# Will this change to a Trainium2 kernel pass its check?

The kernel runs 3 model parts in a row (tinystar, lstm, stablelm) on the 8 cores of one Trainium2 chip. It is written with Tile and Bass and kept as a source tree under src/, which a build step joins into one file. The check builds it, runs it in the instruction-level simulator with the race detector on, and compares the outputs with a reference. The source before the change passes.

## The change

~~~diff
--- a/src/common/norm.py
+++ b/src/common/norm.py
@@ -1,17 +1,25 @@
 from contextlib import nullcontext
 from src.common import moves
-from src.common.types import Act, Alu
+from src.common.types import BF16, Act, Alu
+STATS = 6
+def features(t):
+    n = 2 * (t.shape[-1] - STATS)
+    wide = t.bitcast(BF16)
+    return wide[:, 0:n] if len(t.shape) == 2 else wide[:, :, 0:n]
+def beside(t):
+    n = t.shape[-1] - STATS
+    return t[:, n:] if len(t.shape) == 2 else t[:, :, n:]
 def stats(s, chunks, p, eps):
     for i, x in enumerate(chunks):
         s.dve.mark(s.lanes.nc.vector.bn_stats(p.st[:, i, :], x))
-    finish_stats(s, p, eps)
-def finish_stats(s, p, eps):
+    finish_stats(s, p, eps, p.st)
+def finish_stats(s, p, eps, t, view=None):
     nc = s.lanes.nc
     s.dve.wait_self()
-    s.dve.mark(nc.vector.bn_aggr(p.mv[:], p.st[:]))
+    s.dve.mark(nc.vector.bn_aggr(p.mv[:], t[:] if view is None else view))
     s.dve.wait_self()
     s.dve.mark(nc.vector.tensor_scalar(p.rstd[:], p.mv[:, 1:2], eps, None, Alu.add))
-    s.hand(s.dve, p.rstd, p.st, p.mv)
+    s.hand(s.dve, p.rstd, t, p.mv)
 def power(lanes, c, p, send=None):
     with lanes.tc.issue_after(send.ins) if send is not None else nullcontext():
         lanes.nc.gpsimd.tensor_tensor(p.rstd[:], p.rstd[:], c.minus_half[:], Alu.pow)
--- a/src/duet.py
+++ b/src/duet.py
@@ -35,13 +35,16 @@
             for n in steps:
                 project.rows(s, self.arena, self.c, self.ls, n, 7, s.act)
         return piece
+    def rows_beside(self, s):
+        project.rows(s, self.arena, self.c, self.ls, 1, 7, s.dve)
     def first_rows(self, n):
         def piece(s):
-            project.rows(s, self.arena, self.c, self.ls, n, 7, s.dve)
+            if n == 0:
+                project.rows(s, self.arena, self.c, self.ls, n, 7, s.dve)
             project.first_rows(s, self.arena, self.ls, n, 6)
         return piece
-    def statistics(self, s):
-        heads.statistics(s, self.sl)
+    def turned(self, s):
+        heads.turned(s, self.arena, self.c, self.sl)
     def own_columns(self, s):
         load.own_input(s, self.c, self.sl, self.own)
     def qkv(self, part):
@@ -74,19 +77,19 @@
             (self.second_drive, self.pump(3), self.drive(1, low), self.turn(6)),
             (self.drive(1, high), self.own_inputs, self.columns, self.pump(2), self.first_rows(0), self.drive(2, low), self.turn(2), self.decode.prepare),
             (self.first_rows(1), self.pump(2, behind=True), self.drive(2, high), self.turn(4)),
-            (self.statistics, self.drive(3, low + high)),
-            (self.own_columns, self.pump(2), self.qkv(0), self.qkv(1), self.rotate),
-            (self.pump(4), self.queries, self.own_rows(2, 3), self.scores(0), self.rows(0)),
-            (self.pump(4), self.own_rows(4, 5), self.scores(1), self.scores(2), self.rows(1), self.weigh(0), self.weigh(1), self.rows(2), self.spread(0), self.spread(1)),
-            (self.scores(3), self.rows(3), self.weigh(2), self.weigh(3), self.qkv(2), self.mixed(0), self.mixed(1), self.spread(2),
-             self.taken(0), self.finished(0), self.spread(3), self.own_rows(6), self.mixed(2), self.mixed(3)),
+            (self.turned, self.qkv(0), self.qkv(1), self.rotate),
+            (self.own_columns, self.pump(4), self.queries, self.drive(3, low + high), self.scores(0), self.rows(0), self.own_rows(2)),
+            (self.pump(4), self.scores(1), self.scores(2), self.rows(1), self.weigh(0), self.weigh(1), self.rows(2), self.spread(0), self.spread(1),
+             self.own_rows(3)),
+            (self.pump(2), self.scores(3), self.rows(3), self.weigh(2), self.weigh(3), self.mixed(0), self.spread(2), self.spread(3), self.own_rows(4)),
+            (self.qkv(2), self.mixed(1), self.taken(0), self.finished(0), self.own_rows(5, 6), self.mixed(2), self.mixed(3)),
         )
     def sends(self):
         ls, sl, out = self.ls, self.sl, self.outputs
-        first = lambda cores, *rows: [lambda: self.exchange.to_first(*(out.rows(ls, i) for i in rows), kept=[out.tokens(ls, *cores)])]
-        steps = [first((0, 1)), first((2, 3)), [lambda: self.exchange.gather(sl.x[:], ls.first[:])], first((4,)), first((5,), 0), first((6,)),
-                 first((7,), 1) + [lambda: out.store_rows(0)]]
-        return steps + [[out.store_tokens, lambda: out.store_rows(1)]]
+        first = lambda n, *rows: [lambda: self.exchange.to_first(*(out.rows(ls, i) for i in rows), kept=[out.tokens(ls, n)])]
+        store = lambda *ns: [lambda: out.store_tokens(*ns)]
+        return (first(0), first(1), [lambda: self.exchange.gather(sl.x[:], ls.first[:])], first(2) + store(0, 1), first(3), first(4, 0) + store(2, 3),
+                first(5) + [lambda: out.store_rows(0)], store(4, 5))
     def run(self, outputs):
         self.outputs = outputs
         lanes, arena, c, ls, sl = self.lanes, self.arena, self.c, self.ls, self.sl
@@ -97,11 +100,13 @@
             load.small(s, self.ins, sl, self.vectors)
             self.keys.turn(s, 6)
         for n, (pieces, sends) in enumerate(zip(self.pieces(), self.sends())):
-            steps.run(lanes, arena, c, ls, n, self.exchange, pieces, sends)
-            if n == 3:
+            steps.run(lanes, arena, c, ls, n, self.exchange, pieces, sends, self.rows_beside if n == 2 else None)
+            if n == 2:
+                with Section(lanes, "statistics") as s:
+                    heads.statistics(s, sl)
                 norm.power(lanes, c, sl, self.exchange.cc.last_trigger)
                 with Section(lanes, "centre") as s:
-                    heads.turned(s, arena, c, sl)
+                    heads.centre(s, sl)
         with Section(lanes, "mix") as s:
             self.taken(1)(s)
             self.finished(1)(s)
@@ -110,11 +115,11 @@
             self.exchange.gather(sl.mixall[half][:].rearrange("p r u b -> p r (u b)"), sl.mixt[half][:].rearrange("p u b -> p (u b)"))
         output.run(lanes, arena, sl, 0)
         output.run(lanes, arena, sl, 1)
-        rows = [outputs.rows(ls, i) for i in (2, 3)]
+        rows = [outputs.rows(ls, i) for i in (1, 2, 3)]
         last = [(sl.y2all[half][part], sl.y2[half][part], lambda r, half=half, part=part: sl.y2all[half][part, r, :], range(8))
                 for half, part in enumerate((slice(0, 64), slice(64, 128)))]
-        self.exchange.to_first(rows[0], last[0], rows[1], last[1], settle=ls.y0[:])
-        for i in (2, 3):
+        self.exchange.to_first(*rows, *last, settle=ls.y0[:])
+        for i in (1, 2, 3):
             outputs.store_rows(i)
         for half in range(2):
             outputs.store_last(sl.y2all[half], half)
--- a/src/lstm/plan.py
+++ b/src/lstm/plan.py
@@ -1,4 +1,5 @@
 from src.common.types import BF16, F32, P
+from src.common.norm import STATS
 from src.lstm.config import AHEAD, FT, HID, KT, PER, SEQS, STEPS
 class Plan:
     def inputs(self, n, k):
@@ -31,5 +32,5 @@
         self.h0 = [keys.take(f"ls_h0{i}", [SEQS, HID // 2], BF16) for i in range(2)]
         late = arena.region("ring", skip=62 * 1024)
         self.c0 = late.take("ls_c0", [SEQS, P], BF16)
-        self.first = late.take("ls_first", [P, P], BF16)
+        self.first = late.take("ls_first", [P, P // 2 + STATS], F32)
 
--- a/src/lstm/project.py
+++ b/src/lstm/project.py
@@ -1,5 +1,6 @@
 import concourse.bass as bass
 from src.common import moves
+from src.common.norm import beside, features
 from src.common.types import P
 from src.lstm.config import AHEAD, FT, KT, PER, SEQS
 FIRST = (slice(0, SEQS), slice(SEQS, P))
@@ -31,7 +32,10 @@
     ps = arena.bank(bank)[part, 0:P]
     s.claim(s.pe, bank, ("rows", n))
     n = s.pe.mark(nc.tensor.matmul(ps, lhsT=p.natural[:, 0:part.stop - part.start], rhs=p.y1[0][:, n, :], start=True, stop=True))
-    s.give(bank, s.dve, moves.copy_after(s, s.dve, p.first[part, :], ps, (s.pe, n)))
+    out = p.first[part, :]
+    s.give(bank, s.dve, moves.copy_after(s, s.dve, features(out), ps, (s.pe, n)))
+    s.dve.wait_self()
+    s.dve.mark(nc.vector.bn_stats(beside(out), features(out)))
     s.hand(s.pe, p.y1[0])
     s.done(s.pe, p.natural, arena.pairs[bank // 2])
     s.hand(s.dve, p.first)
--- a/src/lstm/steps.py
+++ b/src/lstm/steps.py
@@ -1,29 +1,31 @@
 from src.common.order import Section
 from src.common.warm import warm
 from src.lstm import cell
-def run(lanes, arena, c, p, n, exchange, pieces, after):
+from src.lstm.config import OUT
+def run(lanes, arena, c, p, n, exchange, pieces, after, beside=None):
     i, t = divmod(n, 2)
     with Section(lanes, f"step{n}") as s:
         s.early(s.pe, arena.pairs[i % 2])
         s.early(s.act, p.gate, p.prod, arena.pairs[i % 2])
         s.early(s.dve, p.gate, p.prod, *p.cell, p.send[t])
+        state = p.state[n - 1] if n else p.h0t
         if n == 0:
             for q in cell.ORDER:
-                cell.back(s, arena, p, 0, 0, q, p.h0t)
+                cell.back(s, arena, p, 0, 0, q, state)
             warm(s, arena, 4, c.ident[:], p.w_back[:, 0, :], 8)
             s.done(s.pe, c.ident)
-            def add(q):
+        def add(q):
+            if q == OUT and beside:
+                beside(s)
+            if n == 0:
                 cell.drive(s, arena, c, p, 0, (q,), (0,))
                 return s.pe.n
-            state = p.h0t
-        else:
-            state = p.state[n - 1]
-            add = lambda q: s.pe.mark(cell.back(s, arena, p, i, t, q, state))
+            return s.pe.mark(cell.back(s, arena, p, i, t, q, state))
         cell.advance(s, arena, p, i, t, add)
         s.give(p.w_back.name, s.pe)
-        s.done(s.pe, p.w_back, arena.pairs[i % 2])
-        s.done(s.pe, state)
+        s.done(s.pe, p.w_back, state, arena.pairs[i % 2])
         s.sp.wait(s.dve, s.dve.n)
+        lanes.nc.sync.nop()
         for piece in pieces:
             piece(s)
     exchange.gather(p.state[n][:], p.send[t][:])
--- a/src/outputs.py
+++ b/src/outputs.py
@@ -1,20 +1,24 @@
 from src.common.types import BF16, P
 from src.lstm.config import SEQS, STEPS
 from src.tinystar.config import D
+TOKENS = ((0, 1), (2, 3), (4,), (5,), (6,), (7,))
 class Outputs:
     def __init__(self, nc, outs, pid):
         self.nc, self.outs, self.pid = nc, outs, pid
-        self.y0 = nc.dram_tensor("y0all", [P, 8, D], BF16)
+        self.y0 = {cores: nc.dram_tensor(f"y0all{cores[0]}", [P, len(cores), D], BF16) for cores in TOKENS}
         self.y1 = [nc.dram_tensor(f"y1all{i}", [SEQS, 2, 8 * P], BF16) for i in range(STEPS // 2)]
     def buffers(self):
-        return [self.y0[:, :, :], *(t[:, :, :] for t in self.y1)]
-    def tokens(self, ls, *cores):
-        return self.y0[:, cores[0]:cores[-1] + 1, :], ls.y0[:], lambda r: self.y0[:, r, :], cores
+        return [t[:, :, :] for t in (*self.y0.values(), *self.y1)]
+    def tokens(self, ls, n):
+        cores = TOKENS[n]
+        return self.y0[cores][:, :, :], ls.y0[:], lambda r: self.y0[cores][:, r - cores[0], :], cores
     def rows(self, ls, i):
         return self.y1[i][:, :, :], ls.y1[i][:], lambda r: self.y1[i][:, :, r * P:(r + 1) * P], range(8)
-    def store_tokens(self):
-        self.nc.sync.dma_start(out=self.outs[0].rearrange("(i c) d -> i c d", c=8), in_=self.y0[:, :, :], max_dma_last_dim=512,
-                               cond=self.pid < 1)
+    def store_tokens(self, *ns):
+        for n in ns:
+            cores = TOKENS[n]
+            rows = self.outs[0].rearrange("(i c) d -> i c d", c=8)[:, cores[0]:cores[-1] + 1, :]
+            self.nc.sync.dma_start(out=rows, in_=self.y0[cores][:, :, :], max_dma_last_dim=512, cond=self.pid < 1)
     def store_rows(self, i):
         for t in range(2):
             first = (2 * i + t) * SEQS
--- a/src/schedule.py
+++ b/src/schedule.py
@@ -33,7 +33,7 @@
         for load in loads:
             load.over(slots[slot])
     return [*first, *second[:3], w_back, w_in, h0a, h0b, b_in, w_own, *second[3:], c0, *values[:2], *keys[:12], *w_q, *keys[12:15], *w_v, *w_k,
-            keys[15], *values[2:12], *w_o, *values[12:]]
+            keys[15], *values[2:8], *values[10:12], *w_o, *values[8:10], *values[12:]]
 def run(tc, ins, outs):
     nc = tc.nc
     arena, lanes = Arena(nc), Lanes(tc, DMAS)
--- a/src/stablelm/heads.py
+++ b/src/stablelm/heads.py
@@ -4,17 +4,17 @@
 TURNED = (range(0, 5), range(5, 8))
 def twice(h):
     return (*TURNED[h], *(8 + k for k in TURNED[h]))
-def halves(p):
-    x = p.x[:].rearrange("b r n -> b (r n)")
-    return [x[:, h * 512:(h + 1) * 512] for h in range(2)]
 def statistics(s, p):
-    norm.stats(s, halves(p), p, EPS)
-    s.hand(s.dve, p.x)
+    norm.finish_stats(s, p, EPS, p.x, norm.beside(p.x[:]))
+def centre(s, p):
+    out, x = p.xn[:].rearrange("p (r n) -> p r n", n=P), norm.features(p.x[:])
+    for h in range(2):
+        norm.centre(s, out[:, 4 * h:4 * h + 4], x[:, 4 * h:4 * h + 4], p)
+    s.done(s.dve, p.mv, p.rstd, p.xn, p.x)
 def turned(s, arena, c, p):
-    ready = [norm.centre(s, p.xn[:, h * 512:(h + 1) * 512], x, p) for h, x in enumerate(halves(p))]
-    s.done(s.dve, p.mv, p.rstd, p.xn, p.x)
     for h, lane in enumerate((s.dve, s.act)):
-        n = norm.turn(s, c, 6 + h, arena.bank16(6 + h), [p.xn[:, k * P:(k + 1) * P] for k in TURNED[h]], max(ready))
+        s.claim(s.pe, 6 + h)
+        n = moves.turn(s, c, arena.bank16(6 + h), [p.xn[:, k * P:(k + 1) * P] for k in TURNED[h]])
         lane.wait(s.pe, n)
         scaled(s, lane, arena, p, h)
     s.done(s.pe, p.xn, c.ident, arena.pairs[3])
--- a/src/stablelm/load.py
+++ b/src/stablelm/load.py
@@ -1,4 +1,5 @@
 import concourse.bass as bass
+from src.common import norm
 from src.common.stream import Load, split
 from src.common.types import P, Alu
 from src.stablelm.config import CHUNK, E, GROUPS, KT, OWN, PER
@@ -38,6 +39,6 @@
     halves = (slice(0, KT // 2), slice(KT // 2, KT))
     return [[Load(t, *split(t[:, ks], view(name, ks), 4)) for ks in halves] for t, name in zip((*p.w, p.w_o), "qkvo")]
 def own_input(s, c, p, lane):
-    src = p.x[:].rearrange("b (q r) n -> b q (r n)", r=2)[:, bass.ds(c.pid % 4, 1), :]
-    s.load(lane, p.xown[:], src.rearrange("b q n -> b (q n)"), p.xown, p.x)
+    src = norm.features(p.x[:]).rearrange("b (q r) n -> b q r n", r=2)[:, bass.ds(c.pid % 4, 1)]
+    s.load(lane, p.xown[:].rearrange("b (r n) -> b r n", r=2), src.rearrange("b q r n -> b (q r) n"), p.xown, p.x)
 
--- a/src/stablelm/plan.py
+++ b/src/stablelm/plan.py
@@ -1,4 +1,5 @@
 from src.common.types import BF16, F32, P
+from src.common.norm import STATS
 from src.stablelm.config import BATCH, CHUNK, GROUPS, HALF, HEADS, KT, OWN, PER, ROT, RUN
 KB = 1024
 VALUES = (("ring", 45 * KB), ("ring", 18 * KB), ("ring", 27 * KB), ("ring", 36 * KB), ("raw", 0), ("ring", 0), ("keys", 0), ("keys", 8 * KB))
@@ -22,9 +23,8 @@
         places = [(name, skip + at) for name, skip in VALUES for at in (0, 4 * KB)]
         self.values = [arena.region(name, skip=skip).take(f"sl_v{i}", [P, CHUNK, RUN], BF16) for i, (name, skip) in enumerate(places)]
         early = arena.region("act")
-        self.x = early.take("sl_x", [P, 8, P], BF16)
+        self.x = early.take("sl_x", [P, 8, P // 2 + STATS], F32)
         self.xown = early.take("sl_xown", [P, OWN], BF16)
-        self.st = early.take("sl_st", [P, 2, 6], F32)
         self.mv = early.take("sl_mv", [P, 2], F32)
         self.rstd = early.take("sl_rstd", [P, 1], F32)
         self.stat = early.take("sl_stat", [P, 8, GROUPS], F32)
--- a/src/tinystar/ffn.py
+++ b/src/tinystar/ffn.py
@@ -43,7 +43,7 @@
     awake(4)
     s.pe.wait(s.dve, s.dve.n)
     awake(2)
-    norm.finish_stats(s, p, EPS)
+    norm.finish_stats(s, p, EPS, p.st)
     s.pe.wait(s.dve, s.dve.n)
     awake(2)
 def up(s, arena, p, l, weights, side, counts):
~~~

## Review

The diff changes src/duet.py most: the pieces of steps 3 to 7, the sends, and the place of heads.turned and heads.centre. Which pieces do steps 0 to 4 hold before the change, and how are pump, turn and drive built?

~~~text
$ cat -n src/duet.py | sed -n '1,78p'
1	from src.common import norm
2	from src.common.order import Section
3	from src.common.types import Act
4	from src.common.warm import warm
5	from src.lstm import cell, project, start, steps
6	from src.stablelm import attend, heads, load, output
7	class Duet:
8	    def __init__(self, lanes, arena, c, ls, sl, keys, stream, exchange, ins, vectors):
9	        self.lanes, self.arena, self.c, self.ls, self.sl, self.stream, self.exchange = lanes, arena, c, ls, sl, stream, exchange
10	        self.keys, self.decode = keys, attend.Decode(lanes.nc, arena, c, sl)
11	        self.own, self.vectors, self.ins = lanes.dma(), vectors, ins
12	    def turn(self, n):
13	        return lambda s: self.keys.turn(s, n)
14	    def pump(self, n, behind=False):
15	        def piece(s):
16	            if behind:
17	                s.sp.wait(s.dve, s.dve.n)
18	            self.stream.pump(s, n)
19	        return piece
20	    def drive(self, i, quarters, step=(0, 1)):
21	        return lambda s: cell.drive(s, self.arena, self.c, self.ls, i, quarters, step)
22	    def second_drive(self, s):
23	        self.drive(0, range(4), (1,))(s)
24	    def columns(self, s):
25	        load.columns(s, self.arena, self.c, self.sl, 4)
26	    def warm(self, n):
27	        def piece(s):
28	            warm(s, self.arena, 5, self.c.ident[:], self.ls.w_back[:, 0, :], n)
29	            s.done(s.pe, self.c.ident)
30	        return piece
31	    def own_inputs(self, s):
32	        project.own_columns(s, self.c, self.ls, s.dve)
33	    def own_rows(self, *steps):
34	        def piece(s):
35	            for n in steps:
36	                project.rows(s, self.arena, self.c, self.ls, n, 7, s.act)
37	        return piece
38	    def first_rows(self, n):
39	        def piece(s):
40	            project.rows(s, self.arena, self.c, self.ls, n, 7, s.dve)
41	            project.first_rows(s, self.arena, self.ls, n, 6)
42	        return piece
43	    def statistics(self, s):
44	        heads.statistics(s, self.sl)
45	    def own_columns(self, s):
46	        load.own_input(s, self.c, self.sl, self.own)
47	    def qkv(self, part):
48	        return lambda s: heads.project(s, self.arena, self.c, self.sl, part)
49	    def rotate(self, s):
50	        heads.rotate(s, self.sl)
51	    def queries(self, s):
52	        heads.spread(s, self.arena, self.c, self.sl, self.decode)
53	    def scores(self, g):
54	        return lambda s: self.decode.scores(s, g)
55	    def rows(self, *groups):
56	        return lambda s: self.decode.rows(s, *groups)
57	    def weigh(self, g):
58	        return lambda s: self.decode.weigh(s, g)
59	    def spread(self, g):
60	        return lambda s: self.decode.spread(s, g)
61	    def mixed(self, g):
62	        return lambda s: self.decode.mix(s, g)
63	    def taken(self, half):
64	        def piece(s):
65	            self.decode.take(s, 2 * half)
66	            self.decode.take(s, 2 * half + 1)
67	            self.decode.new_weights(s, half)
68	        return piece
69	    def finished(self, half):
70	        return lambda s: self.decode.finish(s, half)
71	    def pieces(self):
72	        low, high = (0, 1), (2, 3)
73	        return (
74	            (self.second_drive, self.pump(3), self.drive(1, low), self.turn(6)),
75	            (self.drive(1, high), self.own_inputs, self.columns, self.pump(2), self.first_rows(0), self.drive(2, low), self.turn(2), self.decode.prepare),
76	            (self.first_rows(1), self.pump(2, behind=True), self.drive(2, high), self.turn(4)),
77	            (self.statistics, self.drive(3, low + high)),
78	            (self.own_columns, self.pump(2), self.qkv(0), self.qkv(1), self.rotate),
~~~

The lines gave the pieces of steps 0 to 4: pumps, drives, key turns and the first attention parts, and old step 3 ran statistics before drive(3). Section, imported from src/common/order.py at line 2, sets the meaning of early, claim, give, hand and done. How do these wait, and on whom?

~~~text
$ cat -n src/common/order.py | sed -n '1,80p'
1	class Lane:
2	    def __init__(self, engine, sem):
3	        self.engine, self.sem, self.n, self.seen = engine, sem, 0, {}
4	    def mark(self, inst, by=1):
5	        inst.then_inc(self.sem, by)
6	        self.n += by
7	        return self.n
8	    def wait(self, other, n):
9	        if n > self.seen.get(other, 0):
10	            self.engine.wait_ge(other.sem, n)
11	            self.seen[other] = n
12	    def wait_self(self):
13	        self.wait(self, self.n)
14	class Lanes:
15	    def __init__(self, tc, dmas):
16	        nc = tc.nc
17	        self.tc, self.nc = tc, nc
18	        self.spare = [tc.alloc_semaphore(f"dma{i}") for i in range(dmas)]
19	        self.pe = Lane(nc.tensor, tc.alloc_semaphore("lane_pe"))
20	        self.act = Lane(nc.scalar, tc.alloc_semaphore("lane_act"))
21	        self.dve = Lane(nc.vector, tc.alloc_semaphore("lane_dve"))
22	        self.pool = Lane(nc.gpsimd, tc.alloc_semaphore("lane_pool"))
23	        self.sp = Lane(nc.sync, None)
24	        self.dmas = []
25	    def dma(self):
26	        lane = Lane(None, self.spare.pop(0))
27	        self.dmas.append(lane)
28	        return lane
29	class Section:
30	    def __init__(self, lanes, name):
31	        self.lanes, self.name, self.keys, self.credits, self.arrivals = lanes, name, {}, {}, {}
32	        self.ends, self.hands, self.banks = {}, [], {}
33	        self.pe, self.act, self.dve, self.pool, self.sp = lanes.pe, lanes.act, lanes.dve, lanes.pool, lanes.sp
34	    def _all(self):
35	        return [self.pe, self.act, self.dve, self.pool, self.sp, *self.lanes.dmas]
36	    def __enter__(self):
37	        for lane in self._all():
38	            lane.n, lane.seen = 0, {}
39	        self.guard = self.lanes.tc.tile_critical(name=self.name, done=self.keys)
40	        self.guard.__enter__()
41	        return self
42	    def done(self, lane, *tensors):
43	        self.banks.update({(lane, t.name): (lane.n, t) for t in tensors if t.name.startswith("banks")})
44	        self.ends.setdefault(lane, {}).update((t.name, t) for t in tensors if not t.name.startswith("banks"))
45	    def hand(self, lane, *tensors, skip=0):
46	        self.hands.append((lane, lane.n + skip, tensors))
47	    def alone(self, c, lane, *tensors):
48	        self.hand(lane, *tensors)
49	        lane.mark(lane.engine.copy(c.spark[:], c.minus_half[:]) if lane is self.act else lane.engine.engine_nop())
50	    def early(self, lane, *tensors):
51	        lane.engine.clobber_nop([lane.engine.lower_ap(t[:]) for t in tensors])
52	    def give(self, what, lane, n=None):
53	        self.credits.setdefault(what, []).append((lane, lane.n if n is None else n))
54	    def claim(self, lane, *what):
55	        for one in what:
56	            for other, n in self.credits.pop(one, ()):
57	                lane.wait(other, n)
58	    def arrived(self, lane, tensor):
59	        for dma, n in self.arrivals.get(tensor.name, ()):
60	            lane.wait(dma, n)
61	    def load(self, lane, out, in_, *tensors, engine=None, run=None):
62	        cap = {"max_dma_last_dim": run} if run else {}
63	        n = lane.mark((engine or self.lanes.nc.sync).dma_start(out=out, in_=in_, **cap), 16)
64	        if tensors:
65	            self.done(lane, *tensors)
66	        return n
67	    def __exit__(self, *args):
68	        if args[0] is None:
69	            for (lane, _), (n, bank) in self.banks.items():
70	                self.keys.setdefault((lane.sem, n), []).append(bank[:])
71	            for lane, n, tensors in self.hands:
72	                self.keys.setdefault((lane.sem, min(n, lane.n)), []).extend(t[:] for t in tensors)
73	            for lane in self._all():
74	                if lane.n:
75	                    self.keys.setdefault((lane.sem, lane.n), []).extend(t[:] for t in self.ends.get(lane, {}).values())
76	        return self.guard.__exit__(*args)
~~~

order.py showed that claim waits only on credits given earlier in the same Section, that wait remembers counts per engine, and that the exit files the tensors of done and hand under keys of a semaphore and a count. The diff moves turned, qkv, rotate and spread to other steps. Which banks, claims and tiles do the first three of these use in src/stablelm/heads.py?

~~~text
$ cat -n src/stablelm/heads.py | sed -n '1,80p'
1	from src.common import moves, norm
2	from src.common.types import P, Alu, Axis
3	from src.stablelm.config import BATCH, E, EPS, GROUPS, HEADS, KT, OWN, PER, ROT
4	TURNED = (range(0, 5), range(5, 8))
5	def twice(h):
6	    return (*TURNED[h], *(8 + k for k in TURNED[h]))
7	def halves(p):
8	    x = p.x[:].rearrange("b r n -> b (r n)")
9	    return [x[:, h * 512:(h + 1) * 512] for h in range(2)]
10	def statistics(s, p):
11	    norm.stats(s, halves(p), p, EPS)
12	    s.hand(s.dve, p.x)
13	def turned(s, arena, c, p):
14	    ready = [norm.centre(s, p.xn[:, h * 512:(h + 1) * 512], x, p) for h, x in enumerate(halves(p))]
15	    s.done(s.dve, p.mv, p.rstd, p.xn, p.x)
16	    for h, lane in enumerate((s.dve, s.act)):
17	        n = norm.turn(s, c, 6 + h, arena.bank16(6 + h), [p.xn[:, k * P:(k + 1) * P] for k in TURNED[h]], max(ready))
18	        lane.wait(s.pe, n)
19	        scaled(s, lane, arena, p, h)
20	    s.done(s.pe, p.xn, c.ident, arena.pairs[3])
21	def scaled(s, lane, arena, p, h):
22	    ps = arena.bank16(6 + h)
23	    for k in twice(h):
24	        i = k % 8 - TURNED[h][0]
25	        norm.scale(s, lane, p.ht[:, k, :], ps[:, i * P:(i + 1) * P], p.vec[:, k:k + 1], p.vec[:, KT + k:KT + k + 1])
26	    s.give(6 + h, lane)
27	    s.give(("ht", h), lane)
28	    s.done(lane, p.ht, p.vec, arena.pairs[3])
29	def project(s, arena, c, p, n):
30	    nc = s.lanes.nc
31	    bank, cols = 6 + n % 2, slice(n * OWN, (n + 1) * OWN)
32	    s.claim(s.pe, bank)
33	    ps = arena.bank(bank)[:, 0:OWN]
34	    for h in range(2):
35	        s.claim(s.pe, ("ht", h))
36	        for k in twice(h):
37	            nc.tensor.matmul(ps, lhsT=p.ht[:, k, :], rhs=p.w[n][:, k, :], start=k == 0, stop=False)
38	    k = s.pe.mark(nc.tensor.matmul(ps, lhsT=c.ones[:, 0:P], rhs=p.bias[:, cols], start=False, stop=True))
39	    s.give(p.w[n].name, s.pe, k)
40	    lane = s.dve if n % 2 else s.act
41	    s.give(bank, lane, moves.copy_after(s, lane, p.qkv[:, cols], ps, (s.pe, k)))
42	    s.give("qkv", lane)
43	    s.hand(s.pe, p.ht)
44	    s.done(s.pe, p.w[n], p.bias, c.ones, arena.pairs[3])
45	    s.done(lane, p.qkv, arena.pairs[3])
46	def rotate(s, p):
47	    nc = s.lanes.nc
48	    x = p.qkv[:, 0:2 * OWN].rearrange("p (h t r) -> p h t r", h=2 * HEADS, r=ROT)[:, :, 0:2, :]
49	    a, b = (p.rot[:, i, :].rearrange("p (h t r) -> p h t r", t=2, r=ROT) for i in range(2))
50	    s.claim(s.dve, "qkv")
51	    s.dve.wait_self()
52	    s.dve.mark(nc.vector.tensor_tensor(a, x, p.cs[:, 0:2, :].unsqueeze(1).to_broadcast([P, 2 * HEADS, 2, ROT]), Alu.mult))
53	    for t in range(2):
54	        one = p.cs[:, 2 + t:3 + t, :].to_broadcast([P, 2 * HEADS, ROT])
55	        s.dve.mark(nc.vector.tensor_tensor(b[:, :, t, :], x[:, :, 1 - t, :], one, Alu.mult))
56	    s.dve.wait_self()
57	    n = s.dve.mark(nc.vector.tensor_tensor(x, a, b, Alu.add))
58	    s.dve.wait_self()
59	    q, k = p.qkv[:, 0:OWN], p.qkv[:, OWN:2 * OWN]
60	    s.dve.mark(nc.vector.tensor_tensor(k, q, k, Alu.mult))
61	    s.dve.wait_self()
62	    s.dve.mark(nc.vector.tensor_reduce(p.stat[:, 7, :], k.rearrange("p (h e) -> p h e", e=E), axis=Axis.X, op=Alu.add))
63	    moves.copy_after(s, s.act, p.qd[:], q, (s.dve, n))
64	    s.done(s.dve, p.qkv, p.rot, p.cs, p.stat)
65	    s.done(s.act, p.qkv, p.qd)
66	def regroup(s, p, ps, values, out, picks, rows=slice(0, P)):
67	    nc, n = s.lanes.nc, rows.stop - rows.start
68	    spread = p.conv[:, picks, 0:n].rearrange("p (c j) -> p c j", j=PER)
69	    cols = n // PER
70	    first = rows.start // PER
71	    wide = values[:, first:first + cols].unsqueeze(2).to_broadcast([P, cols, PER])
72	    k = s.dve.mark(nc.vector.tensor_tensor(spread, wide, p.place[:].unsqueeze(1).to_broadcast([P, cols, PER]), Alu.mult))
73	    s.pe.wait(s.dve, k)
74	    k = s.pe.mark(nc.tensor.matmul(ps[rows, 0:GROUPS], lhsT=p.conv[:, picks, 0:n], rhs=p.quarter[:], start=True, stop=True))
75	    k = moves.copy_after(s, s.dve, out[rows], ps[rows, 0:GROUPS], (s.pe, k))
76	    s.done(s.pe, p.conv, p.quarter)
77	    s.done(s.dve, p.conv, p.place, p.stat)
78	    return k
79	def spread(s, arena, c, p, decode):
80	    ps = arena.bank16(6)[:, 0:2 * P]
~~~

The diff gives steps.run an added hook, beside, that runs project.rows on bank 7 with the vector lane while cell.advance holds gate banks. Which lines of src/lstm/cell.py set ORDER, drive, back, advance, their banks and their waits?

~~~text
$ grep -rnE . src/lstm/cell.py
1:from src.common.types import P, Act, Alu
2:from src.lstm.config import CELL, FORGET, FT, IN, KT, OUT, SEQS
3:ORDER = (FORGET, IN, CELL, OUT)
4:def gate(arena, i, t, q):
5:    bank = t if q in (FORGET, CELL) else 1 - t
6:    return arena.bank(2 * (i % 2) + bank)[:, q * SEQS:(q + 1) * SEQS]
7:def fold(s, p):
8:    both = p.w_in[:, 0:2, :]
9:    s.dve.mark(s.lanes.nc.vector.tensor_tensor(both, both, p.w_in[:, FT:KT, :], Alu.add))
10:    s.hand(s.dve, p.w_in)
11:def drive(s, arena, c, p, i, quarters, steps=(0, 1)):
12:    nc = s.lanes.nc
13:    s.claim(s.pe, ("gates", i % 2))
14:    for q in quarters:
15:        for t in steps:
16:            out = gate(arena, i, t, q)
17:            for k in range(FT):
18:                nc.tensor.matmul(out, lhsT=p.w_in[:, k, q * P:(q + 1) * P], rhs=p.inputs(2 * i + t, k), start=i > 0 and q == IN and k == 0, stop=False,
19:                                 skip_group_check=True)
20:            last = nc.tensor.matmul(out, lhsT=p.b_in[:, q * P:(q + 1) * P], rhs=c.ones[:, 0:SEQS], start=False, stop=False, skip_group_check=True)
21:    s.pe.mark(last)
22:    s.done(s.pe, p.w_in, p.b_in, *(p.xt[min(2 * i + t, 1)] for t in steps), c.ones, arena.pairs[i % 2])
23:def back(s, arena, p, i, t, q, state):
24:    for k in range(KT):
25:        last = s.lanes.nc.tensor.matmul(gate(arena, i, t, q), lhsT=p.w_back[:, k, q * P:(q + 1) * P], rhs=state[:, k, :],
26:                                        start=i + t == 0 and q in (FORGET, IN) and k == 0, stop=k == KT - 1, skip_group_check=True)
27:    return last
28:def advance(s, arena, p, i, t, add):
29:    nc = s.lanes.nc
30:    old, new = p.cell[t], p.cell[1 - t]
31:    over = {CELL: FORGET, OUT: IN}
32:    read = {}
33:    for q in ORDER:
34:        if q in over:
35:            s.pe.wait(s.act, read[over[q]])
36:        s.act.wait(s.pe, add(q))
37:        read[q] = s.act.mark(nc.scalar.activation(p.gate[:, q, :], gate(arena, i, t, q), Act.Tanh, scale=1.0 if q == CELL else 0.5))
38:        if q == FORGET:
39:            s.dve.wait(s.act, read[q])
40:            s.dve.mark(nc.vector.scalar_tensor_tensor(p.prod[:, 1, :], p.gate[:, q, :], 1.0, old[:], Alu.add, Alu.mult))
(58 lines in all)
~~~

heads.py showed that turned claims banks 6 and 7, which centre no longer shares a Section with, and cell.py line 35 showed pe waiting on act's read before add(CELL) and add(OUT). The beside hook enters in add(OUT). Which waits and credits stand in the rest of cell.advance?

~~~text
$ cat -n src/lstm/cell.py | sed -n '28,58p'
28	def advance(s, arena, p, i, t, add):
29	    nc = s.lanes.nc
30	    old, new = p.cell[t], p.cell[1 - t]
31	    over = {CELL: FORGET, OUT: IN}
32	    read = {}
33	    for q in ORDER:
34	        if q in over:
35	            s.pe.wait(s.act, read[over[q]])
36	        s.act.wait(s.pe, add(q))
37	        read[q] = s.act.mark(nc.scalar.activation(p.gate[:, q, :], gate(arena, i, t, q), Act.Tanh, scale=1.0 if q == CELL else 0.5))
38	        if q == FORGET:
39	            s.dve.wait(s.act, read[q])
40	            s.dve.mark(nc.vector.scalar_tensor_tensor(p.prod[:, 1, :], p.gate[:, q, :], 1.0, old[:], Alu.add, Alu.mult))
41	        if q == CELL:
42	            s.dve.wait(s.act, read[q])
43	            s.dve.mark(nc.vector.scalar_tensor_tensor(p.prod[:, 0, :], p.gate[:, IN, :], 1.0, p.gate[:, q, :], Alu.add, Alu.mult))
44	            s.dve.wait_self()
45	            summed = s.dve.mark(nc.vector.tensor_tensor(p.prod[:, 1, :], p.prod[:, 0, :], p.prod[:, 1, :], Alu.add))
46	    s.give(("gates", i % 2), s.act)
47	    s.done(s.act, arena.pairs[i % 2])
48	    s.act.wait(s.dve, summed)
49	    n = s.act.mark(nc.scalar.activation(p.prod[:, 0, :], p.prod[:, 1, :], Act.Tanh, scale=0.5))
50	    s.dve.wait(s.act, read[OUT])
51	    s.dve.mark(nc.vector.tensor_scalar(p.gate[:, OUT, :], p.gate[:, OUT, :], 0.5, 0.5, Alu.mult, Alu.add))
52	    s.dve.wait_self()
53	    s.dve.mark(nc.vector.tensor_scalar(new[:], p.prod[:, 1, :], 0.5, None, Alu.mult))
54	    s.dve.wait(s.act, n)
55	    s.hand(s.act, p.gate, p.prod)
56	    s.dve.mark(nc.vector.tensor_tensor(p.send[t][:], p.gate[:, OUT, :], p.prod[:, 0, :], Alu.mult))
57	    s.hand(s.dve, p.send[t])
58	    s.hand(s.dve, p.gate, p.prod, *p.cell, skip=1)
~~~

The diff moves scores, rows, weigh, spread and mixed of the decode object built in src/duet.py line 10 from attend.Decode, and places drive(3) before scores(0). Which banks do the scores in src/stablelm/attend.py claim, and do they meet the gate banks?

~~~text
$ cat -n src/stablelm/attend.py | sed -n '1,80p'
1	from src.common import moves
2	from src.common.types import P, Act, Alu, Axis
3	from src.stablelm.config import CHUNK, E, HEADS, OWN, PARTS, PER, SCALE
4	from src.stablelm.heads import regroup
5	SCORES = MIX = (4, 5, 0, 1)
6	class Decode:
7	    def __init__(self, nc, arena, c, p):
8	        self.nc, self.arena, self.c, self.p = nc, arena, c, p
9	        self.counts = {}
10	    def note(self, s, lane, *key):
11	        self.counts.setdefault((s, *key), []).append((lane, lane.n))
12	    def follow(self, s, lane, *key):
13	        for other, n in self.counts.get((s, *key), ()):
14	            lane.wait(other, n)
15	    def prepare(self, s):
16	        for t in (self.p.qx, *self.p.px):
17	            s.dve.mark(self.nc.vector.memset(t[:], 0.0))
18	        s.done(s.dve, self.p.qx, *self.p.px)
19	    def scores(self, s, g):
20	        nc, p, bank = self.nc, self.p, SCORES[g]
21	        s.claim(s.pe, bank)
22	        ps = self.arena.bank(bank)[:, 0:P].rearrange("p (h b) -> p h b", b=PER)
23	        for keys in p.keys[PARTS * g:PARTS * (g + 1)]:
24	            s.claim(s.pe, ("turned", keys.name))
25	        self.follow(s, s.pe, "queries")
26	        for b in range(g * PER, (g + 1) * PER):
27	            keys = p.keys[b // CHUNK]
28	            for t in range(2):
29	                last = nc.tensor.matmul(ps[:, :, b % PER], lhsT=keys[:, b % CHUNK, :, t], rhs=p.qx[:, t, :, b], start=b % PER + t == 0,
30	                                        stop=b % PER + t == PER, skip_group_check=True)
31	        s.pe.mark(last)
32	        self.note(s, s.pe, "scored", g)
33	        for keys in p.keys[PARTS * g:PARTS * (g + 1)]:
34	            s.give(keys.name, s.pe)
35	        s.done(s.pe, p.qx, self.arena.pairs[bank // 2], *p.keys[PARTS * g:PARTS * (g + 1)])
36	    def turned_scores(self, g):
37	        return self.arena.bank(SCORES[g])[:, P:2 * P]
38	    def rows(self, s, *groups):
39	        p, counts = self.p, []
40	        for g in groups:
41	            self.follow(s, s.act, "scored", g)
42	            counts.append(moves.copy(s, s.act, p.scores[:, g, :], self.arena.bank(SCORES[g])[:, 0:P]))
43	            s.done(s.act, p.scores, self.arena.pairs[SCORES[g] // 2])
44	        for g, n in zip(groups, counts):
45	            s.pe.wait(s.act, n)
46	            s.pe.mark(self.nc.tensor.transpose(self.turned_scores(g), p.scores[:, g, :], self.c.ident32[:]))
47	            self.note(s, s.pe, "rows", g)
48	            s.done(s.pe, p.scores, self.arena.pairs[SCORES[g] // 2], self.c.ident32)
49	    def weigh(self, s, g):
50	        nc, p, pair = self.nc, self.p, self.arena.pairs[SCORES[g] // 2]
51	        col = lambda i: p.stat[:, i, g:g + 1]
52	        self.follow(s, s.dve, "rows", g)
53	        s.dve.mark(nc.vector.reduce_max(col(1), self.turned_scores(g), axis=Axis.X))
54	        s.dve.wait_self()
55	        n = s.dve.mark(nc.vector.tensor_scalar(col(1), col(1), col(0), -SCALE, Alu.max, Alu.mult))
56	        s.act.wait(s.dve, n)
57	        s.act.mark(nc.scalar.activation(p.weights[:, g, :], self.turned_scores(g), Act.Exp, bias=col(1), scale=SCALE, accum_out=col(3)))
58	        s.act.mark(nc.scalar.activation(col(2), col(0), Act.Exp, bias=col(1), scale=SCALE))
59	        s.give(SCORES[g], s.act)
60	        self.note(s, s.act, "weighed", g)
61	        s.done(s.dve, p.stat, pair)
62	        s.done(s.act, p.stat, p.weights, pair)
63	    def spread(self, s, g):
64	        nc, p = self.nc, self.p
65	        col = lambda i: p.stat[:, i, g:g + 1]
66	        self.follow(s, s.dve, "weighed", g)
67	        s.dve.mark(nc.vector.tensor_tensor(col(4), col(3), col(2), Alu.add))
68	        s.dve.wait_self()
69	        s.dve.mark(nc.vector.reciprocal(col(4), col(4)))
70	        s.dve.wait_self()
71	        s.dve.mark(nc.vector.tensor_scalar(p.weights[:, g, :], p.weights[:, g, :], col(4), None, Alu.mult))
72	        s.dve.mark(nc.vector.tensor_tensor(col(5), col(2), col(4), Alu.mult))
73	        s.dve.wait_self()
74	        s.dve.mark(nc.vector.transpose(p.back[:, g, :], p.weights[:, g, :]))
75	        s.dve.wait_self()
76	        src = p.back[:, g, :].rearrange("p (r s b) -> p r s b", r=2, s=2)
77	        out = p.px[g][:].rearrange("p r (h s) b -> p h r s b", s=2)
78	        s.act.wait(s.dve, s.dve.n)
79	        for h in range(HEADS):
80	            rows = slice(h * PER, (h + 1) * PER)
~~~

project.rows in the diff now serves step 1 from the beside hook. Which lines of src/lstm/project.py build p.natural, p.y1, the bank claims and the first rows?

~~~text
$ grep -rnE . src/lstm/project.py
1:import concourse.bass as bass
2:from src.common import moves
3:from src.common.types import P
4:from src.lstm.config import AHEAD, FT, KT, PER, SEQS
5:FIRST = (slice(0, SEQS), slice(SEQS, P))
6:def own_columns(s, c, p, lane):
7:    copy = s.lanes.nc.scalar.copy if lane is s.act else s.lanes.nc.vector.tensor_copy
8:    for i, n in enumerate(AHEAD):
9:        src = p.xt[i][:].rearrange("p r (n f b) -> p n f r b", f=FT, b=PER)[:, :, bass.ds(c.pid % FT, 1)]
10:        out = p.xown[:, i:i + n, :].rearrange("p n (f r b) -> p n f r b", f=1, r=8)
11:        lane.mark(copy(out, src))
12:    lane.mark(copy(p.natural[:].rearrange("p (b r) -> p r b", r=8), c.ident[0:SEQS, 0:SEQS].rearrange("p (r b) -> p r b", r=8)))
13:    s.give(p.xown.name, lane)
14:    s.done(lane, p.xown, p.natural, c.ident, *p.xt)
15:def rows(s, arena, c, p, n, bank, lane):
16:    nc, i, t = s.lanes.nc, *divmod(n, 2)
17:    ps = arena.bank(bank)[0:SEQS, 0:P]
18:    s.claim(s.pe, bank, p.xown.name)
19:    for k in range(KT):
20:        nc.tensor.matmul(ps, lhsT=p.state[n][:, k, :], rhs=p.w_own[:, k, :], start=k == 0, stop=False)
21:    nc.tensor.matmul(ps, lhsT=p.xown[:, n, :], rhs=c.ident[:], start=False, stop=False)
22:    k = s.pe.mark(nc.tensor.matmul(ps, lhsT=c.ones[:, 0:SEQS], rhs=p.b_in[:, 4 * P:], start=False, stop=True))
23:    s.done(s.pe, p.w_own, p.state[n], p.xown, p.b_in, c.ident, c.ones, arena.pairs[bank // 2])
24:    k = moves.copy_after(s, lane, p.y1[i][:, t, :], ps, (s.pe, k))
25:    s.give(bank, lane, k)
26:    s.give(("rows", n), lane, k)
27:    s.hand(lane, p.y1[i])
28:    s.done(lane, arena.pairs[bank // 2])
29:def first_rows(s, arena, p, n, bank):
30:    nc, part = s.lanes.nc, FIRST[n]
31:    ps = arena.bank(bank)[part, 0:P]
32:    s.claim(s.pe, bank, ("rows", n))
33:    n = s.pe.mark(nc.tensor.matmul(ps, lhsT=p.natural[:, 0:part.stop - part.start], rhs=p.y1[0][:, n, :], start=True, stop=True))
34:    s.give(bank, s.dve, moves.copy_after(s, s.dve, p.first[part, :], ps, (s.pe, n)))
35:    s.hand(s.pe, p.y1[0])
36:    s.done(s.pe, p.natural, arena.pairs[bank // 2])
37:    s.hand(s.dve, p.first)
38:    s.done(s.dve, arena.pairs[bank // 2])
~~~

attend.py line 5 gives scores(2) bank 0, and cell.py lines 4-6 give step 5 (i=2, t=1) IN and OUT in bank 0. The claim of bank 0 does not meet the credit ("gates", 0) of line 46. Open hazards are the OUT read against scores(2), bank 7 in beside, the tile sizes of x, and the store queue. Which columns do the gates take?

~~~text
$ grep -rnE 'FORGET|SEQS =|SEQS, |^P\b|P = |PARTS|CHUNK =|\.region\("(act|ring)|def region|"ring"|"act"|\.bank\(|"gates"|claim\(s\.pe, [^b]|HEADS,' src
src/outputs.py:2:from src.lstm.config import SEQS, STEPS
src/outputs.py:8:        self.y1 = [nc.dram_tensor(f"y1all{i}", [SEQS, 2, 8 * P], BF16) for i in range(STEPS // 2)]
src/outputs.py:21:            rows = self.outs[1][first:first + SEQS, :].rearrange("(b r) n -> r b n", r=8)
src/tinystar/config.py:2:TOKENS, D, HEADS, E, FFN = 1024, 768, 12, 64, 3072
src/tinystar/config.py:10:PARTS = (slice(0, 512), slice(512, D))
src/tinystar/start.py:6:from src.tinystar.config import E, EPS, NEG, PARTS, ROWS
src/tinystar/start.py:31:    gap = arena.region("act", skip=36 * 1024).take("gap", [P, 2 * P], F32)
src/tinystar/start.py:42:        norm.stats(s, [p.tokens[:, part] for part in PARTS], p, EPS)
src/tinystar/project.py:6:from src.tinystar.config import B_A, B_KV, B_Q, E, G_A, KT, PARTS, PER, ROWS, SCALE
src/tinystar/project.py:16:    ready = max(norm.centre(s, p.xn[:, part], x[:, part], p) for part in PARTS)
src/tinystar/project.py:36:    out = arena.bank(0)[:, 0:P]
src/tinystar/project.py:46:        out = arena.bank(bank)[:, 0:P]
src/tinystar/project.py:78:        s.claim(s.pe, 5)
src/tinystar/plan.py:6:        act = arena.region("act")
src/tinystar/plan.py:11:        act = arena.region("act", skip=12 * 1024)
src/tinystar/plan.py:35:        self.tokens = arena.region("act", skip=37 * 1024).take("ts_tokens", [P, D], BF16)
src/tinystar/plan.py:38:        late = arena.region("act", skip=43904)
src/tinystar/plan.py:46:        ring = arena.region("ring")
src/tinystar/ffn.py:5:from src.tinystar.config import B_M, B_UP, BLOCKS, D, EPS, G_M, KT, PARTS, UT
src/tinystar/ffn.py:16:    return arena.bank(2 + h)[:, 0:PARTS[h].stop - PARTS[h].start]
src/tinystar/ffn.py:18:    nc, part, out = s.lanes.nc, PARTS[h], bank(arena, h)
src/tinystar/ffn.py:27:    for h, (part, n) in enumerate(zip(PARTS, ends)):
src/tinystar/ffn.py:57:                last = nc.tensor.matmul(arena.bank(bank)[:, i * P:(i + 1) * P], lhsT=w[:, k, :], rhs=ht[:, k, :], start=k == 0, stop=k == KT - 1)
src/tinystar/ffn.py:64:            counts[side, t] = s.act.mark(nc.scalar.activation(p.hid[:, side, t, :], arena.bank(bank)[:, i * P:(i + 1) * P], Act.Gelu_apprx_tanh,
src/tinystar/ffn.py:67:    for h, (cols, lane) in enumerate(zip(PARTS, (s.act, s.dve))):
src/tinystar/ffn.py:68:        out = arena.bank(6 + h)[:, 0:cols.stop - cols.start]
src/tinystar/ffn.py:113:                for h, part in enumerate(PARTS)]
src/tinystar/attend.py:43:            out = self.arena.bank(bank + b // 4)
src/tinystar/attend.py:49:        ps = self.arena.bank(bank, 2 if m > 1 else 1)
src/tinystar/attend.py:57:        ps = self.arena.bank(3)[E:E + 1, :]
src/tinystar/attend.py:72:        ps = self.arena.bank(bank)[:, 0:len(unit) * width].rearrange("p (j n) -> p j n", n=width)
src/tinystar/attend.py:84:        self.weighed[g, unit] = s.act.mark(self.nc.scalar.activation(p.pt[n % 4][:, 0:cols], self.arena.bank(bank)[:, 0:cols], Act.Exp))
src/tinystar/attend.py:95:                last = nc.tensor.matmul(self.arena.bank(bank)[:, m * P:m * P + E + 1], lhsT=p.pt[n % 4][:, at:at + P], rhs=p.vt[:, j, 0:E + 1],
src/tinystar/attend.py:100:        ps = self.arena.bank(6 + g % 2).rearrange("p (m n) -> p m n", n=P)
src/tinystar/load.py:4:from src.tinystar.config import B_A, B_KV, B_M, B_Q, B_UP, BLOCKS, D, E, G_A, G_M, HEADS, KT, SCALE
src/tinystar/load.py:18:        load(p.vrows[l][0:HEADS, cols], heads)
src/common/warm.py:4:        last = s.lanes.nc.tensor.matmul(arena.bank(bank), lhsT=lhs, rhs=rhs, start=True, stop=True)
src/common/arena.py:6:    "act": (17 * KB, 47616),
src/common/arena.py:7:    "ring": (17 * KB + 47616, 63 * KB),
src/common/arena.py:31:    def region(self, name, skip=0):
(112 lines in all)
~~~

That list was cut at 40 of 112 lines and did not show the gate columns; it showed the act region as 47616 bytes and ring as 63 KB. Which values does src/lstm/config.py give to SEQS, IN, FORGET, CELL and OUT, so that the columns of OUT in bank 0 can be set against 0 to 128?

~~~text
$ grep -rnE . src/lstm/config.py
1:STEPS, SEQS, HID = 8, 96, 1024
2:KT = HID // 128
3:FT = 6
4:FIRST_I, PER = 32, 12
5:IN, FORGET, CELL, OUT = range(4)
6:AHEAD = (1, STEPS - 1)
~~~

Beside the columns, being in the same bank as another group's columns matters, since scores(2) starts a group with skip_group_check while OUT may still be unread by act. Which pages of docs/ speak of PSUM banks and how the race detector compares accesses?

~~~text
$ grep -rnE '[Rr]ace.?detect|data race|same bank|whole bank|2 ?KB bank|start=True|zero region|pending.?zero' docs
(library or docs, not printed)
~~~

config.py gives OUT=3 and SEQS=96, so OUT fills columns 288 to 384, outside 0 to 128; yet docs 02-psum.md line 206 says unordered accesses are reported per bank and quadrant whatever their bytes. Pump(4) is the piece between advance and the scores in step 5. Does Stream.pump in src/common/stream.py put a wait on pe?

~~~text
$ cat -n src/common/stream.py | sed -n '1,70p'
1	RING = 10
2	RUN, LONG = 512, 1536
3	def split(out, in_, n):
4	    return [(out[:, i:i + n], in_[:, i:i + n]) for i in range(0, out.shape[1], n)]
5	class Load:
6	    def __init__(self, tensor, *copies, run=None):
7	        self.tensor, self.copies, self.names, self.run = tensor, copies, [tensor.name], run
8	    def over(self, *tensors):
9	        self.names += [t.name for t in tensors]
10	        return self
11	class Slots:
12	    def __init__(self, tensors):
13	        self.tensors, self.put, self.got = tensors, 0, 0
14	    def free(self, s, *tensors):
15	        s.hand(s.pe, *tensors)
16	        for t in tensors:
17	            s.give(t.name, s.pe)
18	    def load(self, view, run=RUN):
19	        self.put += 1
20	        t = self.tensors[(self.put - 1) % len(self.tensors)]
21	        return Load(t, *split(t[:], view, 1 if run == RUN else 2), run=run)
22	    def halves(self, low, high, run=RUN):
23	        load, n = self.load(low), 1 if run == RUN else 2
24	        half = load.tensor.shape[0] // 2
25	        return Load(load.tensor, *split(load.tensor[0:half], low, n), *split(load.tensor[half:], high, n), run=run)
26	    def take(self):
27	        self.got += 1
28	        return self.tensors[(self.got - 1) % len(self.tensors)]
29	class Stream:
30	    def __init__(self, lanes):
31	        self.lanes = lanes
32	        self.rings = [lanes.dma() for i in range(RING)]
33	        self.loads, self.sent = [], 0
34	    def add(self, loads):
35	        self.loads += loads
36	    def pump(self, s, n=1):
37	        for load in self.loads[self.sent:self.sent + n]:
38	            lane = self.rings[self.sent % RING]
39	            s.sp.wait(lane, lane.n)
40	            s.claim(s.sp, *load.names)
41	            for out, in_ in load.copies:
42	                s.load(lane, out, in_, run=load.run)
43	            s.hand(lane, load.tensor)
44	            s.arrivals.setdefault(load.tensor.name, []).append((lane, lane.n))
45	            self.sent += 1
~~~

One point that remains is how the detector judges two engines in one PSUM bank. Do the lines around line 206 of docs 02-psum.md exempt disjoint columns or reads?

~~~text
$ cat -n docs/trainium-docs/memories/02-psum.md | sed -n '183,212p'
(library or docs, not printed)
~~~

stream.py lines 36-45 answered that pump puts waits on sp and no wait on pe. Lines 187-206 of 02-psum.md answered that disjoint columns and reads are no exemption, while a different quadrant is. Remaining question: does the check report act's OUT read and the writes of scores(2) in bank 0?

## Verdict

1. The change moves scores(2) from step 6 to step 5. attend.py line 5 gives it bank 0.
2. Before, step 6 had i=3, so its gates lay in banks 2 and 3 (cell.py lines 4-6), and step 5's gate reads lay in an earlier Section, released through done of the pair (line 47).
3. Now step 5 has i=2, t=1: IN and OUT lie in bank 0. Act reads OUT at line 37. The last pe wait on act in advance is for read[IN], line 35, before OUT.
4. Line 46 gives the credit ("gates", 0), but scores claims bank number 0 (attend.py line 21), which has no credit here. Scores(1) claims bank 5; the "queries" key belongs to step 4's Section; no key turn is in step 5; pump puts no wait on pe (stream.py 36-45). rows(1), whose pe wait on act would help, follows scores(2).
5. OUT fills columns 288-384 and the scores 0-128, so the bytes are disjoint, but the detector compares bank and quadrant. This hazard likely fires.
6. drive(3) in step 4 writes banks 2 and 3 after step 3's reads; the step's gates are in 0 and 1: closed. The beside rows claim bank 7, and their dve copy follows dve work that needs no OUT: no cycle seen.
7. Open, weighed lower: the size of sl_x in the act region, ls_first placement, and DMA order of the stores.

Forecast: data race.

## The check

~~~text
tile_stack_tinystar_lstm_stablelm.py: 35 modules, 1737 lines
E   concourse.bass_interp.WorkerRaceCondition: Worker process crashed during simulation: 1 (exit code 1), 3 (exit code 1), 4 (exit code 1), 5 (exit code 1), 6 (exit code 1), 7 (exit code 1)
E   Worker 1 raised bass_rust.PsumBankConflict: PSUM bank conflict (core 0): PE WRITE(banks01) and the earlier Activation READ(banks01) both use PSUM bank 0, partitions 0-31, and nothing orders them: the earlier instruction is Activation instruction #203 and engine PE is only synchronized with Activation instructions through #201. Two engines may not access one 2048-byte PSUM bank within the same 32-partition quadrant at the same time, reads included and whether or not their bytes overlap (here partitions 0-127 on Activation and 0-127 on PE): the bank is one single-ported RAM per partition and the hardware does not arbitrate. On trn2 the NEFF runs to completion and NRT reports TRAINIUM_NC_ERROR_TYPE_PSUM_COLLISION (NRT_EXEC_COMPLETED_WITH_ERR, code 1004), a colliding read can return corrupted data and a colliding Activation or DVE write is mostly dropped; measured for every pairing of a PE write, an Activation read or write and a DVE read or write in one block, clean across quadrants and across banks. Order the two with a semaphore wait, or put them on different banks. (neuron-cc's s
E   Prior Instruction I-3954 : ACT Activation wait:S[lane_pe]>=250 out=[dt.float32@timed_kernel/ls_gate_160_set+288:[[384, 128], [1, 96]]] in=[dt.float32@banks01_set+288:[[1024, 128], [1, 96]], 0, 0.5, 0] func=ActivationFunctionType.Tanh  update:S[lane_act]++1 layer=timed_kernel
E   Current Instruction I-4037 :  PE Matmult wait:S[dma1]>=224 out=[dt.float32@banks01_set:[[1024, 128], [32, 4]]] in=[dt.bfloat16@timed_kernel/sl_qx_246_set+64:[[1024, 128], [128, 4]], dt.bfloat16@timed_kernel/sl_k8_197_set:[[2048, 128], [2, 128]]] start_tensor_calc=True stop_tensor_calc=False tile_size=(128, 128) tile_position=(0, 0)  layer=timed_kernel
E   Prior READ AP: PhysicalAccessPattern(ap=[[1024, 128], [1, 96]], offset=288, dtype=dt.float32, dynamic_ap_info=None, memref='banks01', memsetref='banks01_set', shape_register=None, bass_ap=None)
E   Current WRITE AP: PhysicalAccessPattern(ap=[[1024, 128], [32, 4]], offset=0, dtype=dt.float32, dynamic_ap_info=None, memref='banks01', memsetref='banks01_set', shape_register=None, bass_ap=None)
E   Prior Instruction Traceback:
E     File "test_sim_stack_tinystar_lstm_stablelm.py", line 1161, in test_tile_stack_tinystar_lstm_stablelm
E       _rtest()
E     File "test_sim_stack_tinystar_lstm_stablelm.py", line 867, in test_tile_stack_tinystar_lstm_stablelm
E       _ret = tile_stack_tinystar_lstm_stablelm_kernel(tc, ins, outs)
E     File "src/main.py:10, in tile_stack_tinystar_lstm_stablelm_kernel
E       schedule__run(tc, ins, outs)
E     File "src/schedule.py:52, in schedule__run
E       duet__Duet(lanes, arena, c, ls, sl, keys, stream, exchange, ins, vectors[0]).run(outputs)
E     File "src/duet.py:103, in run
E       lstm_steps__run(lanes, arena, c, ls, n, self.exchange, pieces, sends, self.rows_beside if n == 2 else None)
E     File "src/lstm/steps.py:24, in lstm_steps__run
E       lstm_cell__advance(s, arena, p, i, t, add)
E     File "src/lstm/cell.py:37, in lstm_cell__advance
E       read[q] = s.act.mark(nc.scalar.activation(p.gate[:, q, :], lstm_cell__gate(arena, i, t, q), common_types__Act.Tanh, scale=1.0 if q == lstm_config__CELL else 0.5))
E   Current Instruction Traceback:
E     File "test_sim_stack_tinystar_lstm_stablelm.py", line 1161, in test_tile_stack_tinystar_lstm_stablelm
E       _rtest()
E     File "test_sim_stack_tinystar_lstm_stablelm.py", line 867, in test_tile_stack_tinystar_lstm_stablelm
E       _ret = tile_stack_tinystar_lstm_stablelm_kernel(tc, ins, outs)
E     File "src/main.py:10, in tile_stack_tinystar_lstm_stablelm_kernel
E       schedule__run(tc, ins, outs)
E     File "src/schedule.py:52, in schedule__run
E       duet__Duet(lanes, arena, c, ls, sl, keys, stream, exchange, ins, vectors[0]).run(outputs)
E     File "src/duet.py:103, in run
E       lstm_steps__run(lanes, arena, c, ls, n, self.exchange, pieces, sends, self.rows_beside if n == 2 else None)
E     File "src/lstm/steps.py:30, in lstm_steps__run
E       piece(s)
E     File "src/duet.py:57, in <lambda>
E       return lambda s: self.decode.scores(s, g)
E     File "src/stablelm/attend.py:29, in scores
E       last = nc.tensor.matmul(ps[:, :, b % stablelm_config__PER], lhsT=keys[:, b % stablelm_config__CHUNK, :, t], rhs=p.qx[:, t, :, b], start=b % stablelm_config__PER + t == 0,
E   (The other workers' errors are in this exception's `raised`, and on stderr.)
1 failed
~~~

## Finding the cause

The run answered yes: the detector reports bank 0, with PE synchronized to Activation through #201 and the read being #203. The credit ("gates", 0) of cell.py line 46 counts exactly up to that OUT read. Does claiming that credit in scores order the two accesses, and does the rest pass?

The message names PE's write of banks01 at offset 0 (attend.py line 29) against act's read at offset 288 (cell.py line 37), both in bank 0. In step 5, i=2 and t=1 put OUT in bank 0. Pe waits for act's read of IN before it issues OUT, and for no later count of act before scores(2). The change moved scores(2), which SCORES puts in bank 0, from step 6 (gates in banks 2 and 3) into step 5, after scores(1) in bank 5. Scores claims the bank number, while advance gives its credit under ("gates", i % 2), so the claim finds no count and puts no wait on pe.

~~~diff
--- a/src/stablelm/attend.py
+++ b/src/stablelm/attend.py
@@ -18,7 +18,7 @@
         s.done(s.dve, self.p.qx, *self.p.px)
     def scores(self, s, g):
         nc, p, bank = self.nc, self.p, SCORES[g]
-        s.claim(s.pe, bank)
+        s.claim(s.pe, bank, ("gates", bank // 2))
         ps = self.arena.bank(bank)[:, 0:P].rearrange("p (h b) -> p h b", b=PER)
         for keys in p.keys[PARTS * g:PARTS * (g + 1)]:
             s.claim(s.pe, ("turned", keys.name))
~~~

Pe waits for act's OUT read before scores(2) writes bank 0, so the reported conflict should go. The wait closes no cycle, since that read depends on pe work issued earlier. The check likely passes; the parts left open in the review could still show a further fault.

~~~text
tile_stack_tinystar_lstm_stablelm.py: 35 modules, 1737 lines
Relative error of output 0 in the simulator: 4.566e-03
Relative error of output 1 in the simulator: 4.888e-03
Relative error of output 2 in the simulator: 5.971e-03
1 passed
~~~

## Why

The change moves scores(2), which SCORES in src/stablelm/attend.py puts in bank 0, from step 6 into step 5, where src/lstm/cell.py puts the OUT gate in bank 0 too. Act reads OUT at line 37 of cell.py. Advance gives the credit for that read under ("gates", i % 2), but scores claimed the bank number, so before scores(2) pe had waited for act's IN read and no later one. The first run reported PsumBankConflict in bank 0, with PE synchronized through Activation #201 and the read being #203. With ("gates", bank // 2) added to the claim, and no other edit, the check passed.

In these runs, scores(2) in step 6 passed, its move to step 5 without a wait for act's OUT read failed, and the move with the gates credit claimed passed.

Read before the verdict: src/duet.py:1-78, src/common/order.py:1-80, src/stablelm/heads.py:1-80, src/lstm/cell.py:28-58, src/stablelm/attend.py:1-80, src/common/stream.py:1-70, docs/trainium-docs/memories/02-psum.md:183-212.
